# Will this change to a Trainium2 kernel pass its check?

The kernel runs 3 model parts in a row (dcn, ernie, nllbd) on the 8 cores of one Trainium2 chip. It is written with Tile and Bass and kept as a source tree under src/, which a build step joins into one file. The check builds it, runs it in the instruction-level simulator with the race detector on, and compares the outputs with a reference. The source before the change passes.

## The change

~~~diff
--- a/src/common/stream.py
+++ b/src/common/stream.py
@@ -2,6 +2,13 @@
 from concourse import mybir
 from src.common.spmd import span
 SLOT = 4 * 1024
+PIECE, DEPTH, SEMS = 2048, 3, 16
+def pieces(dst, src):
+    rows, width = dst.shape[1], 2 * math.prod(dst.shape[2:])
+    n = max(1, PIECE // width)
+    for at in range(0, rows, n):
+        to = min(at + n, rows)
+        yield dst[:, at:to], src[:, at:to]
 def fetch(tc, engine, sem, moves, tiles):
     with tc.tile_critical(done={(sem, 16 * len(moves)): tiles}):
         for dst, src in moves:
@@ -13,10 +20,10 @@
 class Stream:
     def __init__(self, tc, pool, base, slots, engine):
         self.tc, self.pool, self.base, self.n, self.engine = tc, pool, base, slots, engine
-        self.sems = [tc.alloc_semaphore(f"slot{i}") for i in range(slots)]
-        self.loads, self.cursor = [], 0
+        self.sems = [tc.alloc_semaphore(f"move{i}") for i in range(SEMS)]
+        self.loads, self.cursor, self.moves = [], 0, 0
         self.owner = [None] * slots
-        self.tiles, self.at = {}, {}
+        self.tiles = {}
     def take(self, load):
         at = self.cursor if self.cursor + load.slots <= self.n else 0
         if any(self.owner[at : at + load.slots]):
@@ -25,11 +32,18 @@
         self.cursor = (at + load.slots) % self.n
         name, dtype = "w_" + load.name.replace(".", "_"), mybir.dt.bfloat16
         self.tiles[load.name] = self.pool.tile([128, *load.shape], dtype, name=name, offset=self.base + at * SLOT)
-        self.at[load.name] = at
         return self.tiles[load.name]
     def issue(self, load, tile):
-        moves = [(view(tile), src) for view, src in load.parts]
-        fetch(self.tc, self.engine, self.sems[self.at[load.name]], moves, [tile])
+        moves = [piece for view, src in load.parts for piece in pieces(view(tile), src)]
+        assert len(moves) + DEPTH <= SEMS, load.name
+        done = {(self.sems[(self.moves + i) % SEMS], 16): [tile] for i in range(len(moves))}
+        with self.tc.tile_critical(done=done):
+            for i, (dst, src) in enumerate(moves):
+                turn, at = divmod(self.moves + i - DEPTH, SEMS)
+                if turn >= 0:
+                    self.engine.wait_ge(self.sems[at], 16 if i >= DEPTH else 16 * (turn + 1))
+                self.engine.dma_start(out=dst, in_=src).then_inc(self.sems[(self.moves + i) % SEMS], 16)
+        self.moves += len(moves)
     def follow(self, loads):
         self.loads += loads
         self.pump()
~~~

## Review

The change rewrites Stream in src/common/stream.py so that one load is cut into pieces, each on its own semaphore from a ring of 16. How does the old file issue, wait, take slots and release tiles?

~~~text
$ cat -n src/common/stream.py | sed -n '1,80p'
1	import math
2	from concourse import mybir
3	from src.common.spmd import span
4	SLOT = 4 * 1024
5	def fetch(tc, engine, sem, moves, tiles):
6	    with tc.tile_critical(done={(sem, 16 * len(moves)): tiles}):
7	        for dst, src in moves:
8	            engine.dma_start(out=dst, in_=src).then_inc(sem, 16)
9	class Load:
10	    def __init__(self, name, shape, parts):
11	        self.name, self.shape, self.parts = name, shape, parts
12	        self.slots = -(-2 * math.prod(shape) // SLOT)
13	class Stream:
14	    def __init__(self, tc, pool, base, slots, engine):
15	        self.tc, self.pool, self.base, self.n, self.engine = tc, pool, base, slots, engine
16	        self.sems = [tc.alloc_semaphore(f"slot{i}") for i in range(slots)]
17	        self.loads, self.cursor = [], 0
18	        self.owner = [None] * slots
19	        self.tiles, self.at = {}, {}
20	    def take(self, load):
21	        at = self.cursor if self.cursor + load.slots <= self.n else 0
22	        if any(self.owner[at : at + load.slots]):
23	            return None
24	        self.owner[at : at + load.slots] = [load.name] * load.slots
25	        self.cursor = (at + load.slots) % self.n
26	        name, dtype = "w_" + load.name.replace(".", "_"), mybir.dt.bfloat16
27	        self.tiles[load.name] = self.pool.tile([128, *load.shape], dtype, name=name, offset=self.base + at * SLOT)
28	        self.at[load.name] = at
29	        return self.tiles[load.name]
30	    def issue(self, load, tile):
31	        moves = [(view(tile), src) for view, src in load.parts]
32	        fetch(self.tc, self.engine, self.sems[self.at[load.name]], moves, [tile])
33	    def follow(self, loads):
34	        self.loads += loads
35	        self.pump()
36	    def pump(self):
37	        while self.loads and (tile := self.take(self.loads[0])) is not None:
38	            self.issue(self.loads.pop(0), tile)
39	    def hold(self, tile):
40	        self.engine.keepalive_nop([self.engine.lower_ap(tile[:])])
41	    def get(self, name):
42	        assert name in self.tiles, f"{name} is not loaded: the ring is too small or out of order"
43	        return self.tiles[name]
44	    def both(self, name):
45	        return self.get(name + ".0"), self.get(name + ".1")
46	    def release(self, *names):
47	        for name in names:
48	            assert name in self.owner, name
49	            self.owner = [None if o == name else o for o in self.owner]
50	        self.pump()
51	def packed(w, n):
52	    return w.rearrange("(p k) c -> p k c", k=n)
53	def halves(name, core, w, half):
54	    n = half // 128
55	    for i, start in enumerate(core.halves(half)):
56	        yield Load(f"{name}.{i}", (n, w.shape[1]), [(lambda t: t[:], packed(w[span(start, half), :], n))])
~~~

The old file puts every part of a load on the one semaphore of its first slot, 16 per part, and release calls pump. The new wait uses 16 for pieces of the same load but a cumulative value for earlier ones. Which files of src build a Stream, call fetch, open a tile_critical or wait on a semaphore by hand?

~~~text
$ grep -rnE 'tile_critical|wait_ge|alloc_semaphore|Stream\(|fetch\(|\.issue\(|then_inc|\.at\b' src
src/ernie/tables.py:9:def fetch(k, core, engine):
src/ernie/tables.py:20:    fetch_group(k.tc, engine, k.tc.alloc_semaphore("ernie_tables"), moves, [n, tq])
src/nllbd/tables.py:8:def fetch(k, engine):
src/nllbd/tables.py:16:    fetch_group(k.tc, engine, k.tc.alloc_semaphore("nllbd_tables"), moves, [rows, tq])
src/nllbd/memory.py:6:def fetch(k, engine):
src/nllbd/memory.py:9:    stream.fetch(k.tc, engine, k.tc.alloc_semaphore("nllbd_mem"), [move], [n])
src/schedule.py:53:        load.fetch(k, load.tiles(k), me, nc.sync)
src/schedule.py:54:        k.stream = Stream(tc, k.arena.sbuf_pool, k.arena.where["ring"], RING, nc.sync)
src/schedule.py:56:        ernie_tables.fetch(k, me, nc.sync)
src/schedule.py:57:        nllbd_tables.fetch(k, nc.sync)
src/schedule.py:99:    memory.fetch(k, k.nc.sync)
src/dcn/load.py:8:def fetch(k, tiles, core, engine):
src/common/stream.py:5:def fetch(tc, engine, sem, moves, tiles):
src/common/stream.py:6:    with tc.tile_critical(done={(sem, 16 * len(moves)): tiles}):
src/common/stream.py:8:            engine.dma_start(out=dst, in_=src).then_inc(sem, 16)
src/common/stream.py:16:        self.sems = [tc.alloc_semaphore(f"slot{i}") for i in range(slots)]
src/common/stream.py:19:        self.tiles, self.at = {}, {}
src/common/stream.py:28:        self.at[load.name] = at
src/common/stream.py:32:        fetch(self.tc, self.engine, self.sems[self.at[load.name]], moves, [tile])
src/common/stream.py:38:            self.issue(self.loads.pop(0), tile)
src/common/vectors.py:5:        self.k, self.at, n = k, {}, 0
src/common/vectors.py:9:            self.at[key] = n
src/common/vectors.py:13:        fetch(k.tc, engine, k.tc.alloc_semaphore(name.replace(".", "_")), moves, [self.raw])
src/common/vectors.py:17:        i = self.at[key] + index
src/common/vectors.py:20:        a, b = self.at[key], self.at[other]
~~~

src opens a tile_critical in stream.py, and the grep over src shows no wait_ge; schedule.py line 54 builds the Stream on nc.sync. What is RING, and where are loads first followed?

~~~text
$ cat -n src/schedule.py | sed -n '1,80p'
1	from contextlib import ExitStack
2	from concourse import mybir
3	from src.common import consts, norms
4	from src.common.arena import Arena
5	from src.common.exchange import Exchange
6	from src.common.kernel import Kernel
7	from src.common.spmd import Core
8	from src.common.stream import SLOT, Stream
9	from src.dcn import config as dcn_config
10	from src.dcn import cross, deep, load, norm
11	from src.dcn import out as dcn_out
12	from src.dcn import plan as dcn_plan
13	from src.ernie import attention, mlp, oproj, qkv
14	from src.ernie import config as ernie_config
15	from src.ernie import out as ernie_out
16	from src.ernie import plan as ernie_plan
17	from src.ernie import tables as ernie_tables
18	from src.nllbd import config as nllbd_config
19	from src.nllbd import inputs, layer, memory
20	from src.nllbd import plan as nllbd_plan
21	from src.nllbd import tables as nllbd_tables
22	BF16 = mybir.dt.bfloat16
23	ET = mybir.EngineType
24	STAGES = [
25	    *("dcn.load", "dcn.c0", "dcn.d1", "dcn.c1", "dcn.d2", "dcn.d3", "ernie.qkv"),
26	    *("early.attn", "early.mlp", "nllbd.mem", "nllbd.run", "late.attn", "late.mlp"),
27	]
28	BESIDE = {
29	    "late.attn": {"early.attn", "early.mlp", "nllbd.mem", "nllbd.run"},
30	    "late.mlp": {"early.mlp", "nllbd.mem", "nllbd.run"},
31	}
32	RING = 27
33	def buffers():
34	    ring = [("ring", (128, RING * SLOT // 2), BF16, STAGES[0], STAGES[-1])]
35	    fixed = [(n, s, d, STAGES[0], STAGES[-1]) for n, s, d in consts.BUFFERS]
36	    return ring + fixed + dcn_plan.BUFFERS + ernie_plan.BUFFERS + nllbd_plan.BUFFERS
37	def shards():
38	    return dcn_config.shards() | ernie_config.shards() | nllbd_config.shards()
39	def run(tc, ins, outs):
40	    nc = tc.nc
41	    k = Kernel(tc, ins, outs)
42	    with ExitStack() as stack:
43	        k.arena = Arena(tc, STAGES, buffers(), BESIDE)
44	        k.arena.open(stack)
45	        k.y0 = nc.dram_tensor("y0_rank0", [1024, 1024], BF16)
46	        k.y1 = nc.dram_tensor("y1_rank0", [768, 1024], BF16)
47	        landing = dcn_plan.SHARED + ernie_plan.SHARED + nllbd_plan.SHARED
48	        for name in landing:
49	            k.new(name)
50	        shared = [k[n][:] for n in landing] + [k.y0[:, :], k.y1[:, :]]
51	        me = Core(nc.sync)
52	        load.vectors(k, nc.scalar)
53	        load.fetch(k, load.tiles(k), me, nc.sync)
54	        k.stream = Stream(tc, k.arena.sbuf_pool, k.arena.where["ring"], RING, nc.sync)
55	        k.stream.follow(dcn_plan.loads(ins, me))
56	        ernie_tables.fetch(k, me, nc.sync)
57	        nllbd_tables.fetch(k, nc.sync)
58	        consts.build(k)
59	        k.exchange = stack.enter_context(Exchange(tc, sems=48, shared=shared))
60	        norms.load_tables(k)
61	        stages(k, me)
62	def stages(k, me):
63	    with k.tc.manual_schedule(engines={ET.PE, ET.Activation, ET.DVE, ET.Pool, ET.SP}):
64	        first_layer(k, me)
65	        early, late = ernie_config.EARLY, ernie_config.LATE
66	        qkv.own(k)
67	        qkv.peer(k)
68	        k.nllbd_vec.cast()
69	        nllbd_tables.mask(k)
70	        steps(memory.run(k, [6, 7]))
71	        k.stream.release("nllbd.memory")
72	        attention.values(k, 0)
73	        rest = other_work(k, late)
74	        fill = lambda gap: steps(rest, FILL.get(gap, 0))
75	        front(k, early, fill)
76	        layer.run(k, [4, 5, 6, 7], fill)
77	        steps(rest)
78	        store(k, 0, [(*k.done0, k.y0[:, :])], k.y0[:, :])
79	        store(k, 1, [(*k.done1, k.y1[:, :]), (*k.done2, k.y1[:, :])], k.y1[:, :])
80	        k.exchange.finish()
~~~

schedule.py gives a ring of 27 slots; the Stream is built at line 54 and first followed at line 55, before manual_schedule opens at line 63. Which pages in docs describe done= in a critical section?

~~~text
$ grep -rnE 'tile_critical|done=' docs
(library or docs, not printed)
~~~

The docs grep pointed to 02-tile.md lines 118 to 160, which say that done counts start at section entry. Do body waits count the same way, and what holds when sections share a semaphore?

~~~text
$ cat -n docs/trainium-docs/programming-models/02-tile.md | sed -n '116,178p'
(library or docs, not printed)
~~~

The page shows that a listed semaphore is counted to the context's end, that the count at entry is added to the body's own wait_ge, and that a section may run ahead of ordinary code its body waits for. Two hazards open here: section order on SP, and a wait on a semaphore the section does not list. The piece count of each load is bound by an assertion of len(moves) + 3 at most 16, so the shape and parts of each Load matter. Which lines of src build a Load or call packed or halves, and which call follow, release or hold?

~~~text
$ grep -rnE 'Load\(|halves\(|packed\(|follow\(|release\(|\.hold\(' src
src/ernie/tables.py:21:    own, other = core.halves(c.HALF)
src/ernie/plan.py:59:    own_first = list(enumerate(core.halves(c.HALF)))
src/ernie/plan.py:61:        return packed(w[n][span(start, c.HALF), :], c.KT)
src/ernie/plan.py:63:    out = [Load("ernie.kv", (2, 2, c.KT, c.DIM), kv), *halves("ernie.q", core, w["q"], c.HALF)]
src/ernie/plan.py:66:        for h, start in enumerate(core.halves(1024))
src/ernie/plan.py:68:    out.append(Load("ernie.o", (2 * c.HEADS, c.HALF), heads))
src/ernie/plan.py:71:        out.append(Load("ernie." + n, (2 * c.KT, c.HIDDEN), parts))
src/ernie/plan.py:72:    return out + [Load("ernie.down", (c.MT, 1024), [(lambda t: t[:], packed(w["down"], c.MT))])]
src/ernie/qkv.py:38:    k.stream.release("ernie.kv")
src/ernie/qkv.py:46:    k.stream.release("ernie.q.0", "ernie.q.1")
src/nllbd/layer.py:15:    k.stream.release("nllbd.small")
src/nllbd/layer.py:20:    k.stream.release("nllbd.down")
src/nllbd/mlp.py:11:    k.stream.release("nllbd.up")
src/nllbd/plan.py:51:    rows = {n: packed(a, c.KT) for n, a in w.items()}
src/nllbd/plan.py:57:        return Load("nllbd." + load, (len(parts), 8, 128), parts)
src/nllbd/plan.py:58:    up = Load("nllbd.up", (8, c.HIDDEN), [(lambda t: t[:], rows["up"])])
src/nllbd/plan.py:59:    down = Load("nllbd.down", (8, 4, 128), [(lambda t, r=r: t[:, r], rows["down"][:, r]) for r in range(8)])
src/schedule.py:55:        k.stream.follow(dcn_plan.loads(ins, me))
src/schedule.py:71:        k.stream.release("nllbd.memory")
src/schedule.py:96:    k.stream.hold(k["dcn.x2o"])
src/schedule.py:98:    k.stream.follow(ernie[:3])
src/schedule.py:100:    k.stream.follow(nllbd[:1] + ernie[3:4])
src/schedule.py:101:    k.stream.follow(ernie[4:] + nllbd[1:])
src/schedule.py:122:    k.stream.release(*("ernie." + n for n in ("o", "gate", "up", "down")))
src/dcn/cross.py:16:    k.stream.release(f"dcn.c{i}.0", f"dcn.c{i}.1")
src/dcn/plan.py:42:    return [load for n in names for load in halves("dcn." + n, core, ins["dcn_w_" + n], sizes.get(n, c.HALF))]
src/dcn/deep.py:15:        k.stream.release("dcn.d1.0", "dcn.d1.1")
src/dcn/deep.py:30:        k.stream.release("dcn.d2.0", "dcn.d2.1")
src/dcn/deep.py:42:        self.k.stream.release("dcn.d3.0", "dcn.d3.1")
src/dcn/load.py:9:    for h, col in enumerate(core.halves(c.HALF)):
src/common/spmd.py:11:    def halves(self, size):
src/common/stream.py:33:    def follow(self, loads):
src/common/stream.py:46:    def release(self, *names):
src/common/stream.py:51:def packed(w, n):
src/common/stream.py:53:def halves(name, core, w, half):
src/common/stream.py:55:    for i, start in enumerate(core.halves(half)):
src/common/stream.py:56:        yield Load(f"{name}.{i}", (n, w.shape[1]), [(lambda t: t[:], packed(w[span(start, half), :], n))])
~~~

A third hazard is the assertion on len(moves). Which shapes and parts do the ernie loads have?

~~~text
$ cat -n src/ernie/plan.py | sed -n '1,73p'
1	from concourse import mybir
2	from src.common.stream import Load, halves, packed
3	from src.common.spmd import span
4	from src.ernie import config as c
5	F32, BF16 = mybir.dt.float32, mybir.dt.bfloat16
6	BOTH = (128, 2 * c.KT, c.TOK)
7	QKV, ATTN = "ernie.qkv", "late.attn"
8	BUFFERS = [
9	    ("ernie.vec.raw", (128, 16), BF16, "dcn.load", "dcn.d3"),
10	    ("ernie.vec.cols", (128, 16), F32, "dcn.load", "late.mlp"),
11	    ("ernie.tab.n", (c.TILE, 4, c.DIM // 2), BF16, "dcn.load", "dcn.d3"),
12	    ("ernie.tab.d", (c.TILE, 4, c.DIM), BF16, "dcn.load", "dcn.d3"),
13	    ("ernie.tab", (128, 2, c.TOK), BF16, "dcn.load", QKV),
14	    ("ernie.tabr", (128, 2, c.TOK), F32, QKV, QKV),
15	    ("ernie.turn", (128, 128), BF16, "dcn.load", QKV),
16	    ("ernie.tq", (128, 2), F32, "dcn.load", "dcn.d3"),
17	    ("ernie.tk", (128, 4, c.KEYS), F32, "dcn.load", "dcn.d3"),
18	    ("ernie.mask", (128, 2, 4, c.KEYS), BF16, "dcn.load", ATTN),
19	    ("ernie.sq", BOTH, BF16, QKV, QKV),
20	    ("ernie.r", (128, c.TOK), F32, QKV, QKV),
21	    ("ernie.gx", BOTH, BF16, QKV, QKV),
22	    ("ernie.kv", (128, 2, c.TOK), BF16, QKV, "early.attn"),
23	    ("ernie.qs", (128, 2, 2, c.TOK), BF16, QKV, QKV),
24	    ("ernie.rope", (128, 2, 2, 2, c.TOK), BF16, QKV, QKV),
25	    ("ernie.kvall", (128, 4, 2, c.TOK), BF16, "dcn.load", ATTN),
26	    ("ernie.vt", (128, c.KEY_TILES, 4, c.KEYS), BF16, QKV, QKV),
27	    ("ernie.v", (128, c.KEY_TILES, c.DIM), BF16, QKV, ATTN),
28	    ("ernie.q", (128, c.UNITS, c.HEADS, c.ROWS), BF16, QKV, ATTN),
29	    ("ernie.st", (128, c.UNITS, 2), F32, QKV, ATTN),
30	    ("ernie.tops", (128, c.UNITS, 2, 2), F32, QKV, ATTN),
31	]
32	SHARED = ["ernie.kvall"]
33	def part_buffers(part):
34	    n, tiles, name = part.n, part.units[0] // 2 + 1, part.name
35	    block = (128, c.KT, n)
36	    attn, rest = name + ".attn", name + ".mlp"
37	    own = [
38	        ("p", (128, 3, tiles, 128), BF16, attn, attn),
39	        ("pt", (128, 2, tiles, 128), BF16, attn, attn),
40	        ("mo", (128, c.HEADS, n), BF16, attn, rest),
41	        ("x1", block, F32, rest, rest),
42	        ("x1o", block, BF16, rest, rest),
43	        ("gx", (128, 2 * c.KT, 2, n), BF16, rest, rest),
44	        ("sq", (128, 2 * c.KT, 2, n), BF16, rest, rest),
45	        ("r", (128, 2 * n), F32, rest, rest),
46	        ("act", (128, 2, 3, part.group, 2 * n), BF16, rest, rest),
47	        ("hid", (128, c.MT, 2 * n), BF16, rest, rest),
48	        ("part", (128, 2, 2, c.KT, n), BF16, rest, rest),
49	        ("yo", block, BF16, rest, rest),
50	        *((f"out{i}", (rows, c.HALF), BF16, rest, rest) for i, rows in enumerate(part.tiles)),
51	    ]
52	    landing = [("mp", (128, c.HEADS, n), BF16), ("x1p", (128, 3, c.KT, n), BF16), ("pp", (128, 4, c.KT, n), BF16)]
53	    own += [(s, shape, d, "dcn.load", rest) for s, shape, d in landing]
54	    return [(f"{name}.{s}", *spec) for s, *spec in own]
55	BUFFERS += part_buffers(c.EARLY) + part_buffers(c.LATE)
56	SHARED += [f"{p.name}.{s}" for p in (c.EARLY, c.LATE) for s in ("mp", "x1p", "pp")]
57	def loads(ins, core):
58	    w = {n: ins[f"ernie_w_{n}"] for n in ("q", "k", "v", "o", "gate", "up", "down")}
59	    own_first = list(enumerate(core.halves(c.HALF)))
60	    def rows(n, start):
61	        return packed(w[n][span(start, c.HALF), :], c.KT)
62	    kv = [(lambda t, h=h, i=i: t[:, h, i], rows(n, start)) for h, start in own_first for i, n in enumerate(("k", "v"))]
63	    out = [Load("ernie.kv", (2, 2, c.KT, c.DIM), kv), *halves("ernie.q", core, w["q"], c.HALF)]
64	    heads = [
65	        (lambda t, h=h: t[:, h * c.HEADS : (h + 1) * c.HEADS], w["o"][span(start, 1024), :].rearrange("(k p) n -> p k n", p=128))
66	        for h, start in enumerate(core.halves(1024))
67	    ]
68	    out.append(Load("ernie.o", (2 * c.HEADS, c.HALF), heads))
69	    for n in ("gate", "up"):
70	        parts = [(lambda t, h=h: t[:, h * c.KT : (h + 1) * c.KT], rows(n, start)) for h, start in own_first]
71	        out.append(Load("ernie." + n, (2 * c.KT, c.HIDDEN), parts))
72	    return out + [Load("ernie.down", (c.MT, 1024), [(lambda t: t[:], packed(w["down"], c.MT))])]
~~~

The nllbd loads are built at lines 51 to 59 of their plan. Which shapes and parts do they have, so that pieces can be counted?

~~~text
$ cat -n src/nllbd/plan.py | sed -n '1,75p'
1	from concourse import mybir
2	from src.common.stream import Load, packed
3	from src.nllbd import config as c
4	F32, BF16 = mybir.dt.float32, mybir.dt.bfloat16
5	ALL = (128, c.KT, c.POS)
6	WIDE = (c.POS, 1024)
7	NORMS = ("g_a", "b_a", "g_c", "b_c", "g_m", "b_m")
8	OWN = ("b_q", "b_k", "b_cq", "b_ck", "b_up")
9	BIAS_ROWS = ("b_v", "b_cv", "b_o", "b_co", "b_down")
10	ROWS = 8 * len(NORMS) + 4 + 4
11	SMALL = {"memory": ("ck", "cv"), "small": ("q", "k", "v", "o", "cq", "co")}
12	MEM, RUN = "ernie.qkv", "nllbd.run"
13	BUFFERS = [
14	    ("nllbd.vec.raw", (128, ROWS), BF16, "dcn.load", MEM),
15	    ("nllbd.vec.cols", (128, ROWS), F32, "dcn.load", RUN),
16	    ("nllbd.rows", (1, len(BIAS_ROWS), 128), BF16, "dcn.load", RUN),
17	    ("nllbd.tq", (c.POS, 1), F32, "dcn.load", MEM),
18	    ("nllbd.tk", (c.POS, c.POS), F32, "dcn.load", MEM),
19	    ("nllbd.mask", (c.POS, c.POS), BF16, "dcn.load", RUN),
20	    ("nllbd.mem.n", (128, c.MEM_TILES, 1024), BF16, "dcn.c1", MEM),
21	    ("nllbd.mem.t", (128, c.KT, c.MEM), BF16, MEM, MEM),
22	    ("nllbd.ck", (128, c.MEM), BF16, MEM, RUN),
23	    ("nllbd.cv", (128, c.MEM_TILES, c.OWN), BF16, MEM, RUN),
24	    ("nllbd.take", WIDE, BF16, "dcn.load", RUN),
25	    ("nllbd.x1", WIDE, F32, RUN, RUN),
26	    ("nllbd.x2", WIDE, F32, RUN, RUN),
27	    ("nllbd.xn", WIDE, BF16, RUN, RUN),
28	    ("nllbd.bn", (c.POS, 2, 6), F32, RUN, RUN),
29	    ("nllbd.mv", (c.POS, 4), F32, RUN, RUN),
30	    ("nllbd.h", ALL, BF16, RUN, RUN),
31	    ("nllbd.qk", (128, 2, c.POS), BF16, RUN, RUN),
32	    ("nllbd.v", (c.POS, 1, c.OWN), BF16, RUN, RUN),
33	    ("nllbd.p", (c.POS, 2, c.MEM), BF16, RUN, RUN),
34	    ("nllbd.pt", (128, 2, c.MEM_TILES, c.POS), BF16, RUN, RUN),
35	    ("nllbd.st", (c.POS, 4, 2), F32, RUN, RUN),
36	    ("nllbd.tops", (c.POS, 4, 2, 2), F32, RUN, RUN),
37	    ("nllbd.mix", (128, 2, c.POS), BF16, RUN, RUN),
38	    ("nllbd.y", (c.POS, 3, c.OWN), BF16, RUN, RUN),
39	    ("nllbd.hid", (128, 4 * c.POS), BF16, RUN, RUN),
40	    ("nllbd.out", WIDE, BF16, RUN, RUN),
41	]
42	LANDING = [
43	    *((f"nllbd.m{i}", ALL, BF16, "dcn.load", RUN) for i in range(2)),
44	    *((f"nllbd.y{i}", (c.POS, 8, c.OWN), BF16, "dcn.load", RUN) for i in range(3)),
45	    ("nllbd.hall", (128, 8, 4 * c.POS), BF16, "dcn.load", RUN),
46	]
47	BUFFERS += LANDING
48	SHARED = ["nllbd.take", *(name for name, *_ in LANDING)]
49	def loads(ins, core):
50	    w = {n: ins["nllbd_w_" + n] for names in (*SMALL.values(), ("up", "down")) for n in names}
51	    rows = {n: packed(a, c.KT) for n, a in w.items()}
52	    for n in ("o", "co"):
53	        rows[n] = w[n].rearrange("(k p) n -> p k n", p=128)
54	    rows["down"] = w["down"].rearrange("(r p b) n -> p r b n", r=8, b=4)
55	    def several(load):
56	        parts = [(lambda t, i=i: t[:, i], rows[n]) for i, n in enumerate(SMALL[load])]
57	        return Load("nllbd." + load, (len(parts), 8, 128), parts)
58	    up = Load("nllbd.up", (8, c.HIDDEN), [(lambda t: t[:], rows["up"])])
59	    down = Load("nllbd.down", (8, 4, 128), [(lambda t, r=r: t[:, r], rows["down"][:, r]) for r in range(8)])
60	    return [several("memory"), several("small"), up, down]
~~~

The dcn loads come from halves at line 42 with a size table. Which names and halves do they have?

~~~text
$ cat -n src/dcn/plan.py | sed -n '1,45p'
1	from concourse import mybir
2	from src.common.stream import halves
3	from src.dcn import config as c
4	F32, BF16 = mybir.dt.float32, mybir.dt.bfloat16
5	BLOCK = (128, c.KT, c.ROWS)
6	BUFFERS = [
7	    ("dcn.n0", (c.LEAD, 2, c.HALF), BF16, "dcn.load", "dcn.load"),
8	    ("dcn.n1", (c.NEXT, 2, c.HALF), BF16, "dcn.load", "dcn.load"),
9	    ("dcn.n2", (c.NEXT, 2, c.HALF), BF16, "dcn.load", "dcn.load"),
10	    ("dcn.vec.raw", (128, 36), BF16, "dcn.load", "dcn.load"),
11	    ("dcn.vec.cols", (128, 36), F32, "dcn.load", "dcn.d3"),
12	    ("dcn.x0o", BLOCK, BF16, "dcn.load", "dcn.d2"),
13	    ("dcn.x0p", BLOCK, BF16, "dcn.load", "dcn.d2"),
14	    ("dcn.x1o", BLOCK, BF16, "dcn.c0", "dcn.d2"),
15	    ("dcn.x1p", BLOCK, BF16, "dcn.load", "dcn.c1"),
16	    ("dcn.x2o", BLOCK, BF16, "dcn.c1", "dcn.d2"),
17	    ("dcn.x2p", BLOCK, BF16, "dcn.load", "dcn.d2"),
18	    ("dcn.x3o", BLOCK, BF16, "dcn.d2", "dcn.d2"),
19	    ("dcn.h1o", (128, 2 * c.KT, c.ROWS), BF16, "dcn.d1", "dcn.d3"),
20	    ("dcn.h1p", (128, 2 * c.KT, c.ROWS), BF16, "dcn.load", "dcn.d2"),
21	    ("dcn.h2o", BLOCK, BF16, "dcn.d2", "ernie.qkv"),
22	    ("dcn.h2p", BLOCK, BF16, "dcn.load", "dcn.d3"),
23	    ("dcn.tmp", (128, 2, c.ROWS), BF16, "dcn.load", "dcn.d2"),
24	    ("dcn.cen", BLOCK, BF16, "dcn.d2", "dcn.d3"),
25	    ("dcn.sq", BLOCK, BF16, "dcn.d2", "dcn.d2"),
26	    ("dcn.stat.o", (128, 2, c.ROWS), F32, "dcn.d2", "ernie.qkv"),
27	    ("dcn.stat.p", (128, 2, c.ROWS), F32, "dcn.load", "dcn.d3"),
28	    ("dcn.work", BLOCK, F32, "dcn.d3", "dcn.d3"),
29	    ("dcn.t", BLOCK, BF16, "dcn.d3", "dcn.d3"),
30	    ("dcn.ab", (128, 2, c.ROWS), BF16, "dcn.d3", "dcn.d3"),
31	    ("dcn.small", (128, 3, c.ROWS), F32, "dcn.d3", "dcn.d3"),
32	    ("dcn.yo", BLOCK, BF16, "dcn.d3", "late.mlp"),
33	    ("dcn.yp", (128, c.KT, 2 * c.NEXT), BF16, "dcn.load", "ernie.qkv"),
34	    ("dcn.out0", (c.LEAD, c.HALF), BF16, "late.attn", "late.attn"),
35	    ("dcn.out1", (c.NEXT, c.HALF), BF16, "late.attn", "late.attn"),
36	    ("dcn.out2", (c.NEXT, c.HALF), BF16, "late.attn", "late.attn"),
37	]
38	SHARED = ["dcn.x1p", "dcn.x2p", "dcn.h1p", "dcn.h2p", "dcn.stat.p", "dcn.yp"]
39	def loads(ins, core):
40	    sizes = {"d2": 2 * c.HALF}
41	    names = ("c0", "d1", "c1", "d2", "c2", "d3")
42	    return [load for n in names for load in halves("dcn." + n, core, ins["dcn_w_" + n], sizes.get(n, c.HALF))]
~~~

The piece counts of the loads depend on constants in the config files. What values do HALF, DIM, KT, HIDDEN, HEADS and MT have?

~~~text
$ grep -rnE '^[A-Z_, ]+ = ' src
src/ernie/config.py:2:STRIDE = 4
src/ernie/config.py:3:TOK = 192
src/ernie/config.py:4:TILE = 96
src/ernie/config.py:5:HALF = 512
src/ernie/config.py:6:KT = HALF // 128
src/ernie/config.py:7:HEADS = 8
src/ernie/config.py:8:DIM = 128
src/ernie/config.py:9:ROWS = 16
src/ernie/config.py:10:UNITS = TOK // ROWS
src/ernie/config.py:11:KEYS = 32
src/ernie/config.py:12:KEY_TILES = TOK // KEYS
src/ernie/config.py:13:HIDDEN = 768
src/ernie/config.py:14:MT = HIDDEN // 128
src/ernie/config.py:15:SCALE = 0.088388348
src/ernie/config.py:16:EPS = 1e-6
src/ernie/config.py:17:NEG = -(2.0**30)
src/ernie/config.py:31:EARLY = Part("early", 0, 48, 3, (48,))
src/ernie/config.py:32:LATE = Part("late", 48, 144, 1, (72, 72))
src/ernie/tables.py:8:ALU = mybir.AluOpType
src/ernie/mlp.py:5:ALU = mybir.AluOpType
src/ernie/mlp.py:6:ACT = mybir.ActivationFunctionType
src/ernie/plan.py:6:BOTH = (128, 2 * c.KT, c.TOK)
src/ernie/plan.py:7:QKV, ATTN = "ernie.qkv", "late.attn"
src/ernie/plan.py:8:BUFFERS = [
src/ernie/plan.py:32:SHARED = ["ernie.kvall"]
src/ernie/qkv.py:6:ALU = mybir.AluOpType
src/ernie/qkv.py:7:KV, STAT, Q, ROT = 4, 5, (6, 7, 0, 1), (2, 3)
src/ernie/oproj.py:5:ALU = mybir.AluOpType
src/nllbd/proj.py:6:ACT = mybir.ActivationFunctionType
src/nllbd/proj.py:7:ALU = mybir.AluOpType
src/nllbd/config.py:1:POS = 96
src/nllbd/config.py:2:PART = POS // 2
src/nllbd/config.py:3:KT = 8
src/nllbd/config.py:4:DIM = 64
src/nllbd/config.py:5:HEADS = 2
src/nllbd/config.py:6:OWN = HEADS * DIM
src/nllbd/config.py:7:MEM = 384
src/nllbd/config.py:8:MEM_TILES = MEM // 128
src/nllbd/config.py:9:HIDDEN = 512
src/nllbd/config.py:10:SCALE = 0.125
(102 lines in all)
~~~

With KT 4, HALF 512, HIDDEN 768 and MT 6, ernie.down gives 6 pieces, ernie.gate and ernie.up 8 each, ernie.o 8, and nllbd.down 8, each under the 13 the assertion allows. That closes the assertion for those loads. Section order on SP is still open. What does 02-tile.md, in the lines before those read, promise on the order of sections on one engine outside the manual schedule?

~~~text
$ cat -n docs/trainium-docs/programming-models/02-tile.md | sed -n '80,116p'
(library or docs, not printed)
~~~

Line 110 says that order outside a manual schedule comes from a simulation which usually takes the first traced ready instruction. A further hazard is now named: a piece semaphore can be raised by the next turn before a reader on another engine has waited for the earlier value. Which docs lines say when the detector reports that?

~~~text
$ grep -rnE '([Rr]ace detector|semaphore race|[Ss]emaphore.*(race|unordered)|different increments|increment.*(race|reports))' docs
(library or docs, not printed)
~~~

The detector lines found did not show a rule on a piece semaphore raised before a reader waits; line 324 of 02-tile.md warns that a section's wait can be scheduled ahead of its increment and hang. The order outside the manual schedule and the base of unlisted waits remain open. How does the check come out?

## Verdict

1. The change cuts each load into row pieces on 16 rotating semaphores and makes SP wait for the piece three back. Before, a load's parts shared its first slot's semaphore and Stream made no wait_ge.
2. Assertion: it allows 13 pieces. The largest loads give at most 8: ernie.o 4+4 with two rows a piece, gate and up 4+4 with one row a piece, ernie.down 6, nllbd.down 8 with one piece a part; a dcn.d2 load has 1024/128 = 8 rows, so at most 8 pieces. The assertion is closed.
3. Counts: 02-tile.md line 157 adds the entry count to a body's wait, so 16 fits pieces of the same load. The first three waits name earlier pieces; 13+3 = 16 keeps these off the section's own list, so 16*(turn+1) must be the full count. Likely right, but no line read says an unlisted wait keeps its plain value: open.
4. Memory: ring offsets and release are unchanged; line 147 makes a tile finished when all its keys are reached, and line 151 onward keeps the waits for earlier work. Memory is closed by the page.
5. Reuse: line 157 holds an increment until the previous count is complete; a late reader's wait still passes. The detector's view is open, likely harmless, since line 114 shares Tile's own DMA semaphores similarly.
6. Order, the weightiest risk: in the manual schedule SP keeps written order. The follow at schedule.py line 55 is outside; line 110 says usually first traced, line 324 warns of a hang. Likely the traced order holds.
7. The kernel likely passes.

Forecast: passes.

## The check

~~~text
tile_stack_dcn_ernie_nllbd.py: 37 modules, 1404 lines
Relative error of output 0 in the simulator: 4.282e-03
Relative error of output 1 in the simulator: 5.282e-03
Relative error of output 2 in the simulator: 6.229e-03
1 passed
~~~

## What the pass rests on

The changed kernel passed, so no order hung and the plain count for earlier pieces was reachable. The count of 16 for pieces of the same load looks like the choice with the most weight, as sections after the first 16 pieces enter with a count above 0. Which lines read the dcn weights, and which file packs them?

~~~text
$ grep -rnE '"hbm"|shape\[1\]|both\(|get\(f?"dcn|stream\.get' src
src/ernie/config.py:34:    die = ("core_b", "hbm")
src/ernie/config.py:35:    out = {f"ernie_w_{n}": (None, "hbm") for n in ("q", "k", "v", "o")}
src/ernie/mlp.py:10:    weights = [strided(k.stream.get("ernie." + w)[:], c.MT) for w in ("gate", "up")]
src/ernie/mlp.py:27:    w = k.stream.get("ernie.down")[:].rearrange("p k (b c m) -> p b k m c", b=2, m=c.KT)
src/ernie/attention.py:49:        out = [p[:, 4 * i : 4 * i + x.shape[1] // 128].rearrange("p t n -> p (t n)") for i, x in enumerate(ps)]
src/ernie/qkv.py:22:        w = k.stream.get("ernie.kv")[:, half].rearrange("p m k c -> p k m c")
src/ernie/qkv.py:25:        w = blocked(k.stream.get(f"ernie.q.{half}")[:])
src/ernie/qkv.py:48:    nc, tab, n = k.nc, k["ernie.tabr"], raw.shape[1]
src/ernie/oproj.py:8:    w = strided(k.stream.get("ernie.o")[:], c.KT)
src/nllbd/proj.py:10:    return k.stream.get("nllbd." + load)[:, plan.SMALL[load].index(name)]
src/nllbd/proj.py:16:    nc, blocks = k.nc, x.shape[1]
src/nllbd/config.py:13:ALL = ("core_a", "core_b", "hbm")
src/nllbd/layer.py:19:    proj.output(k, 2, k.stream.get("nllbd.down")[:].rearrange("p r b n -> p (r b) n"), hidden, "b_down", x2, out, banks[1], fill)
src/nllbd/mlp.py:6:    w, hid = k.stream.get("nllbd.up"), k.new("nllbd.hid")
src/nllbd/attention.py:8:    n = keys.shape[1]
src/dcn/cross.py:8:    w = [strided(t[:], c.KT) for t in k.stream.both(f"dcn.c{i}")]
src/dcn/config.py:10:    cols = (None, "hbm")
src/dcn/config.py:12:    out |= {f"dcn_b_{n}": ("hbm",) for n in ("c0", "c1", "c2", "d1", "d2", "d3", "n")}
src/dcn/config.py:13:    out["dcn_g_n"] = ("hbm",)
src/dcn/deep.py:10:    w = [strided(t[:], 2 * c.KT) for t in k.stream.both("dcn.d1")]
src/dcn/deep.py:21:    w, peer = [strided(t[:], c.KT) for t in k.stream.both("dcn.d2")], k["dcn.h1p"]
src/dcn/deep.py:37:        w = strided(self.k.stream.get("dcn.d3.0")[:], c.KT)
src/dcn/deep.py:40:        w, peer = strided(self.k.stream.get("dcn.d3.1")[:], c.KT), self.k["dcn.h2p"]
src/common/stream.py:7:    rows, width = dst.shape[1], 2 * math.prod(dst.shape[2:])
src/common/stream.py:58:    def both(self, name):
src/common/stream.py:70:        yield Load(f"{name}.{i}", (n, w.shape[1]), [(lambda t: t[:], packed(w[span(start, half), :], n))])
src/common/norms.py:12:    blocks = [p[:, i, :] for p in parts for i in range(p.shape[1])]
src/common/norms.py:17:    for i in range(x.shape[1]):
src/common/norms.py:21:    return ap.rearrange("p (o w) -> p o w", o=1).broadcast_to([ap.shape[0], n, ap.shape[1]])
~~~

Which shapes do dcn_w_d1, dcn_w_d2, dcn_w_d3 and ernie_w_q have in the reference?

~~~text
$ cat -n reference.py | sed -n '17,20p'
17	def setup_inputs():
18	    ks = jax.random.split(jax.random.key(0), 56)
19	    return {'dcn_x': _draw(ks[0], (1024, 1024), 1.0, 0.0), 'dcn_w_c0': _draw(ks[1], (1024, 1024), 0.0125, 0.0), 'dcn_b_c0': _draw(ks[2], (1024,), 0.1, 0.0), 'dcn_w_c1': _draw(ks[3], (1024, 1024), 0.0125, 0.0), 'dcn_b_c1': _draw(ks[4], (1024,), 0.1, 0.0), 'dcn_w_c2': _draw(ks[5], (1024, 1024), 0.0125, 0.0), 'dcn_b_c2': _draw(ks[6], (1024,), 0.1, 0.0), 'dcn_g_n': _draw(ks[7], (1024,), 0.1, 1.0), 'dcn_b_n': _draw(ks[8], (1024,), 0.1, 0.0), 'dcn_w_d1': _draw(ks[9], (1024, 2048), 0.03125, 0.0), 'dcn_b_d1': _draw(ks[10], (2048,), 0.1, 0.0), 'dcn_w_d2': _draw(ks[11], (2048, 1024), 0.030936, 0.0), 'dcn_b_d2': _draw(ks[12], (1024,), 0.1, 0.0), 'dcn_w_d3': _draw(ks[13], (1024, 1024), 0.04375, 0.0), 'dcn_b_d3': _draw(ks[14], (1024,), 0.1, 0.0), 'ernie_g_a': _draw(ks[17], (1024,), 0.1, 1.0), 'ernie_w_q': _draw(ks[18], (1024, 2048), 0.040625, 0.0), 'ernie_w_k': _draw(ks[19], (1024, 256), 0.040625,
20
~~~

How does the first cross layer read both halves of the weight, and with what columns?

~~~text
$ cat -n src/dcn/cross.py | sed -n '1,50p'
1	from concourse import mybir
2	from src.common.matmul import Accumulators, project, strided
3	from src.dcn import config as c
4	ALU = mybir.AluOpType
5	def layer(k, i, banks):
6	    nc, v = k.nc, k.dcn_vec
7	    first, xo, xp = k["dcn.x0o"], k[f"dcn.x{i}o"], k[f"dcn.x{i}p"]
8	    w = [strided(t[:], c.KT) for t in k.stream.both(f"dcn.c{i}")]
9	    acc = Accumulators(k, banks, c.ROWS, c.KT)
10	    project(k, acc, range(c.KT), [(w[0], 0, xo, c.KT), (w[1], 0, xp, c.KT)])
11	    out = k.new(f"dcn.x{i + 1}o")
12	    for m in range(c.KT):
13	        tmp = k.tmp[:, m % 2, :]
14	        nc.vector.scalar_tensor_tensor(tmp, acc(m), v.col(f"c{i}", m), first[:, m, :], op0=ALU.add, op1=ALU.mult)
15	        nc.vector.tensor_tensor(out[:, m, :], tmp, xo[:, m, :], op=ALU.add)
16	    k.stream.release(f"dcn.c{i}.0", f"dcn.c{i}.1")
17	    if i < 2:
18	        k.exchange.swap([(k[f"dcn.x{i + 1}p"][:], out[:])])
~~~

The lines show 4 column blocks for dcn.c weights and 8 for dcn.d1, so widths are 1024 and 2048 bytes: c0 and c1 give 2 pieces per load, d1 and d2 give 4. dcn.d2.0 then starts at piece 2*2+2*4+2*2 = 16. Does a total count on a listed semaphore hang its fourth piece?

The count 16 in issue is for a wait on a semaphore the section lists, to which Tile adds the count at entry. The patch uses the running total 16*(turn+1) there too. dcn.d2.0 starts at piece 16 and enters with 16 on semaphore move0; before its fourth piece, i = 3, SP waits for piece 16, with turn 1 and value 32. With 16 added that is 48, while two increments of 16 bring 32. SP should wait for ever on move0, a deadlock of the run.

~~~diff
--- a/src/common/stream.py
+++ b/src/common/stream.py
@@ -41,7 +41,7 @@
             for i, (dst, src) in enumerate(moves):
                 turn, at = divmod(self.moves + i - DEPTH, SEMS)
                 if turn >= 0:
-                    self.engine.wait_ge(self.sems[at], 16 if i >= DEPTH else 16 * (turn + 1))
+                    self.engine.wait_ge(self.sems[at], 16 * (turn + 1))
                 self.engine.dma_start(out=dst, in_=src).then_inc(self.sems[(self.moves + i) % SEMS], 16)
         self.moves += len(moves)
     def follow(self, loads):
~~~

The run should deadlock: SP likely stands in the section of dcn.d2.0, waiting for semaphore move0 to reach 48 while it holds 32.

~~~text
tile_stack_dcn_ernie_nllbd.py: 37 modules, 1404 lines
E   concourse.bass_interp.DeadlockException: Deadlock detected!
Core 4 deadlocked waiting for Sem102 (move0), sem=32 is_ge 48 in I-14530
Core 4 deadlocked waiting for Sem179 (PE_88), sem=152 is_ge 184 in I-1228
Core 4 deadlocked waiting for Sem105 (move3), sem=16 is_ge 32 in I-11618
Core 4 deadlocked waiting for Sem179 (PE_88), sem=152 is_ge 208 in I-1395
Core 4 deadlocked waiting for Sem180 (Activation_88), sem=10 is_ge 12 in I-11761:  PL EventSemaphore wait:S[Activation_88]>=12  layer=timed_kernel
(cores stuck: [0, 1, 2, 3, 4, 5, 6, 7]; every core's waits and its program are in check.log)
1 failed
~~~

## Why

In src/common/stream.py, issue waits for the piece three back with two kinds of count. For a section with done=, 02-tile.md says that the body's own wait_ge on a listed semaphore is raised by that semaphore's count at entry, so 16 fits a piece of the same load. A piece of an earlier load gets the running total 16 * (turn + 1). With the running total in both cases, core 4 stopped at move0 with 32 against 48, which is 16 at entry plus 32. The passing run shows that the totals for earlier pieces were reachable; the runs do not isolate the section order before the manual schedule. In these runs, waits on listed semaphores held when counted from section entry, and a running total hung where the semaphore entered with a count above 0.

Read before the verdict: src/common/stream.py:1-80, src/schedule.py:1-80, docs/trainium-docs/programming-models/02-tile.md:116-178, src/ernie/plan.py:1-73, src/nllbd/plan.py:1-75, src/dcn/plan.py:1-45, docs/trainium-docs/programming-models/02-tile.md:80-116.
